# Will this change to a Trainium2 kernel pass its check?

The kernel runs 4 model parts in a row (deberta, vae, musicgen, opt350) on the 8 cores of one Trainium2 chip. It is written with Tile and Bass and kept as a source tree under src/, which a build step joins into one file. The check builds it, runs it in the instruction-level simulator with the race detector on, and compares the outputs with a reference. The source before the change passes.

## The change

~~~diff
--- a/src/deberta/attention.py
+++ b/src/deberta/attention.py
@@ -6,111 +6,143 @@
 LOWEST = -3.0e38
 UNITS = 5 * HEADS
 EARLY = 3
-V_AT = (0, 64, 192)
-def attend(k, d):
-    nc, arena = k.nc, k.arena
-    at = {name: {} for name in ("score", "top", "neg", "exp", "turn_a", "turn_b", "keep_a", "keep_b", "mix", "out")}
-    def score(u):
+STEPS = ("score", "top", "neg", "exp", "turn_a", "turn_b", "keep_a", "keep_b", "mix", "out", "turn_out", "send")
+class Attention:
+    def __init__(self, k, d, s):
+        self.k, self.d, self.nc, self.arena = k, d, k.nc, k.arena
+        self.pe, self.act, self.dve, self.pool = s.pe, s.act, s.dve, s.pool
+        self.window = s.dma["window"]
+        self.at = {name: {} for name in STEPS}
+    def scores(self, u):
+        return self.arena.bank(3 * (u % 2), 3)
+    def score(self, u):
         h, i = divmod(u, 5)
         p0 = 64 * (h % 2)
-        qT, kT = d.qT[h // 2][p0:p0 + 64, 128 * i:128 * i + 128], d.kT[h // 2][p0:p0 + 64, :]
+        qT, kT = self.d.qT[h // 2][p0:p0 + 64, 128 * i:128 * i + 128], self.d.kT[h // 2][p0:p0 + 64, :]
         if u > 1:
-            pe.after(dve, at["top"][u - 2])
+            self.pe.after(self.dve, self.at["top"][u - 2])
         if u > 5:
-            pe.after(dve, at["out"][u - 6])
-        ps = arena.bank(3 * (u % 2), 3)
+            self.pe.after(self.dve, self.at["out"][u - 6])
         for c0, c1 in ((0, 512), (512, 1024), (1024, 1280)):
-            mm = nc.tensor.matmul(ps[:, c0:c1], qT, kT[:, c0:c1], start=True, stop=True)
-        at["score"][u] = pe.up(mm)
-    def top(u):
+            mm = self.nc.tensor.matmul(self.scores(u)[:, c0:c1], qT, kT[:, c0:c1], start=True, stop=True)
+        self.at["score"][u] = self.pe.up(mm)
+    def top(self, u):
+        d, (h, i) = self.d, divmod(u, 5)
+        self.dve.after(self.pe, self.at["mix"][u - 4] if u > 3 else self.at["score"][u])
+        if u > 1:
+            self.dve.after(self.act, self.at["exp"][u - 2])
+        if u == 10:
+            self.dve.after(self.window)
+        win = d.win[h % 2][0][:] if i == 0 else d.win[h % 2][1][:, 1024 - 256 * i:1024 - 256 * i + TOKENS]
+        self.at["top"][u] = self.dve.up(self.nc.vector.tensor_tensor_reduce(
+            d.s[u % 2][:], self.scores(u)[:, 0:TOKENS], win, 1.0, LOWEST, ALU.add, ALU.max, d.small[:, u, 0:1]))
+    def negate(self, u):
+        small = self.d.small
+        self.pool.after(self.dve, self.at["top"][u])
+        self.at["neg"][u] = self.pool.up(self.nc.gpsimd.tensor_scalar(small[:, u, 1:2], small[:, u, 0:1], -1.0, None, ALU.mult))
+    def exp(self, u):
+        d = self.d
+        self.act.after(self.pool, self.at["neg"][u])
+        if u > 1:
+            self.act.after(self.pe, self.at["turn_b"][u - 2])
+        self.at["exp"][u] = self.act.up(self.nc.scalar.activation(
+            d.p[u % 2][:], d.s[u % 2][:], ACT.Exp, bias=d.small[:, u, 1:2], accum_out=d.small[:, u, 2:3]))
+    def turned(self, bank, n):
+        return self.arena.bank_bf(bank)[:, 0:128 * n].rearrange("p (a t) -> p a t", t=128)
+    def turn(self, u):
+        if u < UNITS:
+            self.pe.after(self.act, self.at["exp"][u])
+        if u > 0:
+            self.pe.after(self.dve, max(self.at["keep_a"].get(u - 1, 0), self.at["send"].get(u - 4, 0)))
+        if u < UNITS:
+            self.turn_blocks(u, "turn_a", self.turned(6, EARLY), 0)
+        if u >= 8:
+            self.turn_out(u - 3)
+        if u < UNITS:
+            if u > 0:
+                self.pe.after(self.act, self.at["keep_b"][u - 1])
+            self.turn_blocks(u, "turn_b", self.turned(7, 10 - EARLY), EARLY)
+    def turn_blocks(self, u, name, ps, first):
+        for r in range(ps.shape[1]):
+            block = self.d.p[u % 2][:, 128 * (first + r):128 * (first + r) + 128]
+            mm = self.nc.tensor.transpose(ps[:, r, :], block, self.k.consts.eye[:])
+        self.at[name][u] = self.pe.up(mm)
+    def turn_out(self, u):
         h, i = divmod(u, 5)
-        dve.after(pe, at["mix"][u - 4] if u > 3 else at["score"][u])
+        c0, p0 = (0, 0) if h == 1 else (128, 64)
+        self.pe.after(self.dve, self.at["out"][u])
+        ps = self.arena.bank_bf(6)[p0:128, 512:640]
+        self.at["turn_out"][u] = self.pe.up(self.nc.tensor.transpose(ps, self.d.mix[:, i, c0:c0 + 128 - p0], self.k.consts.eye[:]))
+    def keep_a(self, u):
+        self.dve.after(self.pe, self.at["turn_a"][u])
         if u > 1:
-            dve.after(act, at["exp"][u - 2])
-        if u == 10:
-            dve.after(window)
-        win = d.win[h % 2][0][:] if i == 0 else d.win[h % 2][1][:, 1024 - 256 * i:1024 - 256 * i + TOKENS]
-        at["top"][u] = dve.up(nc.vector.tensor_tensor_reduce(
-            d.s[u % 2][:], arena.bank(3 * (u % 2), 3)[:, 0:TOKENS], win, 1.0, LOWEST, ALU.add, ALU.max, d.small[:, u, 0:1]))
-    def negate(u):
-        pool.after(dve, at["top"][u])
-        at["neg"][u] = pool.up(nc.gpsimd.tensor_scalar(d.small[:, u, 1:2], d.small[:, u, 0:1], -1.0, None, ALU.mult))
-    def exp(u):
-        act.after(pool, at["neg"][u])
+            self.dve.after(self.pe, self.at["mix"][u - 2])
+        self.at["keep_a"][u] = self.dve.up(self.nc.vector.tensor_copy(self.d.pT[u % 2][:, 0:EARLY, :], self.turned(6, EARLY)))
+    def keep_b(self, u):
+        self.act.after(self.pe, self.at["turn_b"][u])
         if u > 1:
-            act.after(pe, at["turn_b"][u - 2])
-        at["exp"][u] = act.up(nc.scalar.activation(d.p[u % 2][:], d.s[u % 2][:], ACT.Exp, bias=d.small[:, u, 1:2]))
-    def turned(bank, n):
-        return arena.bank_bf(bank)[:, 0:128 * n].rearrange("p (a t) -> p a t", t=128)
-    def turn(u):
-        pe.after(act, at["exp"][u])
-        for name, bank, r0, r1 in (("a", 6, 0, EARLY), ("b", 7, EARLY, 10)):
-            if u > 0:
-                pe.after(dve if name == "a" else act, at["keep_" + name][u - 1])
-            ps = turned(bank, r1 - r0)
-            for r in range(r0, r1):
-                mm = nc.tensor.transpose(ps[:, r - r0, :], d.p[u % 2][:, 128 * r:128 * r + 128], k.consts.eye[:])
-            at["turn_" + name][u] = pe.up(mm)
-    def keep_a(u):
-        dve.after(pe, at["turn_a"][u])
-        if u > 1:
-            dve.after(pe, at["mix"][u - 2])
-        at["keep_a"][u] = dve.up(nc.vector.tensor_copy(d.pT[u % 2][:, 0:EARLY, :], turned(6, EARLY)))
-    def keep_b(u):
-        act.after(pe, at["turn_b"][u])
-        if u > 1:
-            act.after(pe, at["mix"][u - 2])
-        at["keep_b"][u] = act.up(nc.scalar.copy(d.pT[u % 2][:, EARLY:10, :], turned(7, 10 - EARLY)))
-    def mix(u):
-        h, c = u // 5, V_AT[u // 5]
-        pe.after(dve, at["keep_a"][u])
-        pe.after(act, at["keep_b"][u])
-        if u > 1:
-            pe.after(dve, at["out"][u - 2])
-        ps = arena.bank(3 * (u % 2) + 2)[:, 256:384]
+            self.act.after(self.pe, self.at["mix"][u - 2])
+        self.at["keep_b"][u] = self.act.up(self.nc.scalar.copy(self.d.pT[u % 2][:, EARLY:10, :], self.turned(7, 10 - EARLY)))
+    def mix(self, u):
+        d, h = self.d, u // 5
+        self.pe.after(self.dve, self.at["keep_a"][u])
+        self.pe.after(self.act, self.at["keep_b"][u])
+        if u > 3:
+            self.pe.after(self.dve, self.at["out"][u - 4])
         for r in range(10):
-            mm = nc.tensor.matmul(ps, d.v[:, r, c:c + 128], d.pT[u % 2][:, r, :], start=r == 0, stop=r == 9)
-        at["mix"][u] = pe.up(mm)
-    def out(u):
+            mm = self.nc.tensor.matmul(self.mixed(u), d.pT[u % 2][:, r, :], d.v[:, r, 64 * h:64 * h + 64], start=r == 0, stop=r == 9)
+        self.at["mix"][u] = self.pe.up(mm)
+    def mixed(self, u):
+        return self.scores(u)[:, TOKENS:TOKENS + 64]
+    def out(self, u):
+        d, (h, i) = self.d, divmod(u, 5)
+        inv = d.small[:, u, 3:4]
+        self.dve.after(self.act, self.at["exp"][u])
+        self.dve.up(self.nc.vector.reciprocal(inv, d.small[:, u, 2:3]))
+        self.dve.after(self.pe, self.at["mix"][u])
+        self.dve.after(self.dve)
+        self.at["out"][u] = self.dve.up(self.nc.vector.tensor_scalar(d.mix[:, i, 64 * h:64 * h + 64], self.mixed(u), inv, None, ALU.mult))
+    def send(self, u):
         h, i = divmod(u, 5)
-        rows, sums = (slice(0, 64), slice(64, 128)) if h == 0 else (slice(64, 128), slice(0, 64))
-        ps = backwards(arena.bank(3 * (u % 2) + 2)[:, 256:384])
-        to = (d.mixA if h < 2 else d.mixB)[rows]
+        rows = slice(0, 128) if h == 1 else slice(64, 128)
+        ps = backwards(self.arena.bank_bf(6)[rows, 512:640])
+        to = (self.d.mixA if h == 1 else self.d.mixB)[rows]
         to, q = (to[:, :, 0:16], 16) if i == 0 else (to[:, 2 * i - 2:2 * i, 16:80], 64)
-        dve.after(pe, at["mix"][u])
-        inv, view = d.inv[rows, u % 2, :], ps.rearrange("p (s q) -> p s q", q=q)
-        dve.up(nc.vector.reciprocal(inv, ps[sums]))
-        dve.after(dve)
-        at["out"][u] = dve.up(nc.vector.tensor_tensor(to, view[rows], inv.rearrange("p (s q) -> p s q", q=q), ALU.mult))
+        self.dve.after(self.pe, self.at["turn_out"][u])
+        self.at["send"][u] = self.dve.up(self.nc.vector.tensor_copy(to, ps.rearrange("p (s q) -> p s q", q=q)))
+def attend(k, d):
     with k.sections.open("d_attend", dma=("window",)) as s:
-        pe, act, dve, pool, window = s.pe, s.act, s.dve, s.pool, s.dma["window"]
-        score(0)
-        for tick in range(UNITS + 4):
-            if tick + 1 < UNITS:
-                score(tick + 1)
-            if tick < UNITS:
-                top(tick)
-                negate(tick)
-            if 1 <= tick < UNITS + 1:
-                exp(tick - 1)
+        a = Attention(k, d, s)
+        a.score(0)
+        for tick in range(UNITS + 5):
+            live = lambda back: 0 <= tick - back < UNITS
+            if live(-1):
+                a.score(tick + 1)
+            if live(0):
+                a.top(tick)
+                a.negate(tick)
+            if live(1):
+                a.exp(tick - 1)
             if tick == 5:
-                nc.sync.wait_ge(dve.sem, at["top"][4])
+                k.nc.sync.wait_ge(s.dve.sem, a.at["top"][4])
                 for dma in load_window(k, d, 2):
-                    window.up(dma, 16)
-            if 2 <= tick < UNITS + 2:
-                turn(tick - 2)
-            if 4 <= tick:
-                out(tick - 4)
-            if 2 <= tick < UNITS + 2:
-                keep_a(tick - 2)
-                keep_b(tick - 2)
-            if 3 <= tick < UNITS + 3:
-                mix(tick - 3)
-            if tick == 13:
-                dve.last(d.mixA)
-        dve.last(d.mixB, *d.s, *d.pT, d.small, d.inv, arena.psum, *d.win[0], *d.win[1])
-        act.last(*d.s, *d.p, *d.pT, d.small, arena.psum)
-        pool.last(d.small)
-        pe.last(*d.qT, *d.kT, *d.p, *d.pT, d.v, arena.psum, k.consts.eye)
-        window.last(*d.win[0])
+                    a.window.up(dma, 16)
+            if tick >= 2:
+                a.turn(tick - 2)
+            if live(4):
+                a.out(tick - 4)
+            if live(2):
+                a.keep_a(tick - 2)
+                a.keep_b(tick - 2)
+            if live(5) and tick - 5 >= 5:
+                a.send(tick - 5)
+            if live(3):
+                a.mix(tick - 3)
+            if tick == 14:
+                s.dve.last(d.mixA)
+        s.dve.last(d.mixB, d.mix, *d.s, *d.pT, d.small, k.arena.psum, *d.win[0], *d.win[1])
+        s.act.last(*d.s, *d.p, *d.pT, d.small, k.arena.psum)
+        s.pool.last(d.small)
+        s.pe.last(*d.qT, *d.kT, *d.p, *d.pT, d.v, d.mix, k.arena.psum, k.consts.eye)
+        a.window.last(*d.win[0])
 
--- a/src/deberta/plan.py
+++ b/src/deberta/plan.py
@@ -17,8 +17,9 @@
         self.kT = [at(f"d_kT{i}", [128, TOKENS], BF, o + 2_560 * i) for i in range(2)]
         o += 5_120
         self.qT = [at(f"d_qT{i}", [128, QUERIES], BF, o + 1_280 * i) for i in range(2)]
-        self.v = at("d_v", [128, TOKENS // 128, 320], BF, o + 2_560)
-        o += 8_960
+        self.v = at("d_v", [128, TOKENS // 128, 192], BF, o + 2_560)
+        self.mix = at("d_mix", [128, 5, 192], BF, o + 6_400)
+        o += 8_320
         self.win = [(at(f"d_winA{i}", [128, TOKENS], BF, o + 6_656 * i), at(f"d_winB{i}", [128, 2048], BF, o + 6_656 * i + 2_560)) for i in range(2)]
         o += 13_312
         self.pT = [at(f"d_pT{i}", [128, 10, 128], BF, o + 2_560 * i) for i in range(2)]
@@ -31,8 +32,7 @@
         o += 5_120
         self.small = at("d_small", [128, 15, 4], F32, o)
         self.b_v = at("d_bv", [128, 192], BF, o + 256)
-        self.inv = at("d_inv", [128, 2, 128], F32, o + 640)
-        o += 1_664
+        o += 640
         self.w_oA = at("d_w_oA", [128, 4, KB * 128], BF, o)
         self.w_oB = at("d_w_oB", [128, 2, KB * 128], BF, o + 6_144)
         o += 9_216
--- a/src/deberta/qkv.py
+++ b/src/deberta/qkv.py
@@ -6,8 +6,6 @@
     nc, bank = k.nc, k.arena.bank
     w_q, w_k, w_v = d.w_qkv
     n = 0
-    nc.gpsimd.memset(d.v[:, :, 64:128], 1.0)
-    nc.gpsimd.memset(d.v[:, :, 192:256], 1.0)
     for half, width in ((0, 128), (1, 64)):
         for c0, c1 in ((0, 512), (512, 1024), (1024, 1280)):
             ps = bank(n % 8)[0:width, 0:c1 - c0]
@@ -25,7 +23,5 @@
         ps = bank(n % 8)[:, 0:192]
         n += 1
         accumulate(nc, ps, [(d.xT[:, a, 128 * i:128 * i + 128], w_v[:, a, :]) for a in range(KB)])
-        heads = lambda t: t.rearrange("p (h e) -> p h e", e=64)
-        out = d.v[:, i, :].rearrange("p (h e) -> p h e", e=64)[:, 0:5:2, :]
-        nc.vector.tensor_tensor(out, heads(ps), heads(d.b_v[:]), ALU.add)
+        nc.vector.tensor_tensor(d.v[:, i, :], ps, d.b_v[:], ALU.add)
 
~~~

## Review

The diff rewrites attend in src/deberta/attention.py as a class with new waits and a new d.mix tile. Starting from that hunk: what does the old file import and define, such as backwards and load_window, and on what did each engine wait before the change?

~~~text
$ cat -n src/deberta/attention.py | sed -n '1,60p'
1	from concourse import mybir
2	from src.common.gemm import backwards
3	from src.deberta.config import HEADS, TOKENS
4	from src.deberta.load import load_window
5	ALU, ACT = mybir.AluOpType, mybir.ActivationFunctionType
6	LOWEST = -3.0e38
7	UNITS = 5 * HEADS
8	EARLY = 3
9	V_AT = (0, 64, 192)
10	def attend(k, d):
11	    nc, arena = k.nc, k.arena
12	    at = {name: {} for name in ("score", "top", "neg", "exp", "turn_a", "turn_b", "keep_a", "keep_b", "mix", "out")}
13	    def score(u):
14	        h, i = divmod(u, 5)
15	        p0 = 64 * (h % 2)
16	        qT, kT = d.qT[h // 2][p0:p0 + 64, 128 * i:128 * i + 128], d.kT[h // 2][p0:p0 + 64, :]
17	        if u > 1:
18	            pe.after(dve, at["top"][u - 2])
19	        if u > 5:
20	            pe.after(dve, at["out"][u - 6])
21	        ps = arena.bank(3 * (u % 2), 3)
22	        for c0, c1 in ((0, 512), (512, 1024), (1024, 1280)):
23	            mm = nc.tensor.matmul(ps[:, c0:c1], qT, kT[:, c0:c1], start=True, stop=True)
24	        at["score"][u] = pe.up(mm)
25	    def top(u):
26	        h, i = divmod(u, 5)
27	        dve.after(pe, at["mix"][u - 4] if u > 3 else at["score"][u])
28	        if u > 1:
29	            dve.after(act, at["exp"][u - 2])
30	        if u == 10:
31	            dve.after(window)
32	        win = d.win[h % 2][0][:] if i == 0 else d.win[h % 2][1][:, 1024 - 256 * i:1024 - 256 * i + TOKENS]
33	        at["top"][u] = dve.up(nc.vector.tensor_tensor_reduce(
34	            d.s[u % 2][:], arena.bank(3 * (u % 2), 3)[:, 0:TOKENS], win, 1.0, LOWEST, ALU.add, ALU.max, d.small[:, u, 0:1]))
35	    def negate(u):
36	        pool.after(dve, at["top"][u])
37	        at["neg"][u] = pool.up(nc.gpsimd.tensor_scalar(d.small[:, u, 1:2], d.small[:, u, 0:1], -1.0, None, ALU.mult))
38	    def exp(u):
39	        act.after(pool, at["neg"][u])
40	        if u > 1:
41	            act.after(pe, at["turn_b"][u - 2])
42	        at["exp"][u] = act.up(nc.scalar.activation(d.p[u % 2][:], d.s[u % 2][:], ACT.Exp, bias=d.small[:, u, 1:2]))
43	    def turned(bank, n):
44	        return arena.bank_bf(bank)[:, 0:128 * n].rearrange("p (a t) -> p a t", t=128)
45	    def turn(u):
46	        pe.after(act, at["exp"][u])
47	        for name, bank, r0, r1 in (("a", 6, 0, EARLY), ("b", 7, EARLY, 10)):
48	            if u > 0:
49	                pe.after(dve if name == "a" else act, at["keep_" + name][u - 1])
50	            ps = turned(bank, r1 - r0)
51	            for r in range(r0, r1):
52	                mm = nc.tensor.transpose(ps[:, r - r0, :], d.p[u % 2][:, 128 * r:128 * r + 128], k.consts.eye[:])
53	            at["turn_" + name][u] = pe.up(mm)
54	    def keep_a(u):
55	        dve.after(pe, at["turn_a"][u])
56	        if u > 1:
57	            dve.after(pe, at["mix"][u - 2])
58	        at["keep_a"][u] = dve.up(nc.vector.tensor_copy(d.pT[u % 2][:, 0:EARLY, :], turned(6, EARLY)))
59	    def keep_b(u):
60	        act.after(pe, at["turn_b"][u])
~~~

The diff calls arena.bank, arena.bank_bf, backwards, pe.after, dve.up and dve.last, and drops d.inv. Where in src are these helpers defined, and does any other file still read d.inv, d.v, d.mixA, d.mixB or d.small?

~~~text
$ grep -rnE 'def (bank|bank_bf|backwards|after|up|last|open|load_window|at|accumulate)\b|d\.inv|d\.v\b|\.mixA|\.mixB|d\.small|\.b_v' src
src/deberta/layer.py:15:    scatter(k.tc, d.gotA[:], d.mixA[:], "R p S t -> S p R t")
src/deberta/layer.py:16:    scatter(k.tc, d.gotB[64:128], d.mixB[64:128], "R p S t -> S p R t")
src/deberta/plan.py:27:        self.mixA = at("d_mixA", [128, 8, HALF], BF, o)
src/deberta/plan.py:28:        self.mixB = at("d_mixB", [128, 8, HALF], BF, o + 1_280)
src/deberta/plan.py:33:        self.b_v = at("d_bv", [128, 192], BF, o + 256)
src/deberta/attention.py:34:            d.s[u % 2][:], arena.bank(3 * (u % 2), 3)[:, 0:TOKENS], win, 1.0, LOWEST, ALU.add, ALU.max, d.small[:, u, 0:1]))
src/deberta/attention.py:37:        at["neg"][u] = pool.up(nc.gpsimd.tensor_scalar(d.small[:, u, 1:2], d.small[:, u, 0:1], -1.0, None, ALU.mult))
src/deberta/attention.py:42:        at["exp"][u] = act.up(nc.scalar.activation(d.p[u % 2][:], d.s[u % 2][:], ACT.Exp, bias=d.small[:, u, 1:2]))
src/deberta/attention.py:72:            mm = nc.tensor.matmul(ps, d.v[:, r, c:c + 128], d.pT[u % 2][:, r, :], start=r == 0, stop=r == 9)
src/deberta/attention.py:78:        to = (d.mixA if h < 2 else d.mixB)[rows]
src/deberta/attention.py:81:        inv, view = d.inv[rows, u % 2, :], ps.rearrange("p (s q) -> p s q", q=q)
src/deberta/attention.py:110:                dve.last(d.mixA)
src/deberta/attention.py:111:        dve.last(d.mixB, *d.s, *d.pT, d.small, d.inv, arena.psum, *d.win[0], *d.win[1])
src/deberta/attention.py:112:        act.last(*d.s, *d.p, *d.pT, d.small, arena.psum)
src/deberta/attention.py:113:        pool.last(d.small)
src/deberta/attention.py:114:        pe.last(*d.qT, *d.kT, *d.p, *d.pT, d.v, arena.psum, k.consts.eye)
src/deberta/load.py:10:    k.nc.scalar.dma_start(out=d.b_v[:], in_=k.ins["deberta_b_v"][:].unsqueeze(0).to_broadcast([128, 192]))
src/deberta/load.py:11:def load_window(k, d, h):
src/deberta/qkv.py:9:    nc.gpsimd.memset(d.v[:, :, 64:128], 1.0)
src/deberta/qkv.py:10:    nc.gpsimd.memset(d.v[:, :, 192:256], 1.0)
src/deberta/qkv.py:29:        out = d.v[:, i, :].rearrange("p (h e) -> p h e", e=64)[:, 0:5:2, :]
src/deberta/qkv.py:30:        nc.vector.tensor_tensor(out, heads(ps), heads(d.b_v[:]), ALU.add)
src/common/section.py:5:    def up(self, inst, by=1):
src/common/section.py:9:    def after(self, other, n=None):
src/common/section.py:11:    def last(self, *tensors):
src/common/section.py:19:    def open(self, name, dma=()):
src/common/arena.py:18:    def bank(self, i, n=1):
src/common/arena.py:20:    def bank_bf(self, i, n=1):
src/common/gemm.py:2:def accumulate(nc, out, pairs):
src/common/gemm.py:6:def backwards(ap, n=128):
~~~

The grep put up, after, last and open at src/common/section.py:5-19 and showed d.inv read in attention.py alone. Named hazards: d_mix bytes in plan.py, PSUM reuse of mixed(u) and bank 6, the max of two counts in turn, and engine order. What exactly do after and last wait for, and on which counts?

~~~text
$ cat -n src/common/section.py | sed -n '1,60p'
1	ENGINES = ("tensor", "scalar", "vector", "gpsimd", "sync")
2	class Steps:
3	    def __init__(self, engine, sem, done):
4	        self.engine, self.sem, self.done, self.n = engine, sem, done, 0
5	    def up(self, inst, by=1):
6	        inst.then_inc(self.sem, by)
7	        self.n += by
8	        return self.n
9	    def after(self, other, n=None):
10	        self.engine.wait_ge(other.sem, other.n if n is None else n)
11	    def last(self, *tensors):
12	        assert self.n, "nothing counted yet"
13	        self.done.setdefault((self.sem, self.n), []).extend(t if hasattr(t, "space") and hasattr(t, "ap") and not hasattr(t, "alloc_name") else t[:] for t in tensors)
14	class Sections:
15	    def __init__(self, tc, nc, sets=2):
16	        self.tc, self.nc, self.turn = tc, nc, 0
17	        self.sets = [{e: tc.alloc_semaphore(f"step_{e}_{i}") for e in ENGINES[:4]} for i in range(sets)]
18	        self.dma = {}
19	    def open(self, name, dma=()):
20	        sems = self.sets[self.turn % len(self.sets)]
21	        self.turn += 1
22	        for d in dma:
23	            if d not in self.dma:
24	                self.dma[d] = self.tc.alloc_semaphore(f"dma_{d}")
25	        return Section(self, name, sems, {d: self.dma[d] for d in dma})
26	class Section:
27	    def __init__(self, owner, name, sems, dma):
28	        self.done = {}
29	        self.guard = owner.tc.tile_critical(name=name, done=self.done)
30	        nc = owner.nc
31	        self.pe, self.act, self.dve, self.pool = (Steps(getattr(nc, e), sems[e], self.done) for e in ENGINES[:4])
32	        self.dma = {d: Steps(nc.sync, sem, self.done) for d, sem in dma.items()}
33	    def __enter__(self):
34	        self.guard.__enter__()
35	        return self
36	    def __exit__(self, *error):
37	        return self.guard.__exit__(*error)
~~~

after waits for one counter, an engine's or a DMA's, at a given count or at its count so far, and last files tensors under its own count so far, in section.py lines 9-13. From the plan.py hunk: what lies above and below d_v, d_mix and d_small, which tiles share those bytes, and does any offset depend on the removed d_inv or the old 8,960 step?

~~~text
$ cat -n src/deberta/plan.py | sed -n '1,60p'
1	from src.common.arena import BF, F32
2	from src.common.map import DEBERTA_DOWN, DEBERTA_TOKENS, DEBERTA_UP
3	from src.deberta.config import HALF, HB, KB, MINE, QUERIES, TOKENS
4	class Plan:
5	    def __init__(self, arena):
6	        at = arena.place
7	        self.w_up = at("d_w_up", [128, KB, HB * 128], BF, DEBERTA_UP)
8	        self.w_down = at("d_w_down", [128, HB, KB * 128], BF, DEBERTA_DOWN)
9	        o = DEBERTA_TOKENS
10	        self.xT = at("d_xT", [128, KB, TOKENS], BF, o)
11	        self.x = at("d_x", [128, TOKENS // 128, KB * 128], BF, o + 15_360)
12	        self.s = [at(f"d_s{i}", [128, TOKENS], F32, o + 15_360 + 5_120 * i) for i in range(2)]
13	        self.p = [at(f"d_p{i}", [128, TOKENS], BF, o + 25_600 + 2_560 * i) for i in range(2)]
14	        o += 30_720
15	        self.w_qkv = [at(f"d_w_{n}", [128, KB, 192], BF, o + 2_304 * i) for i, n in enumerate("qkv")]
16	        o += 6_912
17	        self.kT = [at(f"d_kT{i}", [128, TOKENS], BF, o + 2_560 * i) for i in range(2)]
18	        o += 5_120
19	        self.qT = [at(f"d_qT{i}", [128, QUERIES], BF, o + 1_280 * i) for i in range(2)]
20	        self.v = at("d_v", [128, TOKENS // 128, 320], BF, o + 2_560)
21	        o += 8_960
22	        self.win = [(at(f"d_winA{i}", [128, TOKENS], BF, o + 6_656 * i), at(f"d_winB{i}", [128, 2048], BF, o + 6_656 * i + 2_560)) for i in range(2)]
23	        o += 13_312
24	        self.pT = [at(f"d_pT{i}", [128, 10, 128], BF, o + 2_560 * i) for i in range(2)]
25	        self.xqT = at("d_xqT", [128, KB, QUERIES], BF, o)
26	        o += 7_680
27	        self.mixA = at("d_mixA", [128, 8, HALF], BF, o)
28	        self.mixB = at("d_mixB", [128, 8, HALF], BF, o + 1_280)
29	        self.gotA = at("d_gotA", [128, 8, HALF], BF, o + 2_560)
30	        self.gotB = at("d_gotB", [128, 8, HALF], BF, o + 3_840)
31	        o += 5_120
32	        self.small = at("d_small", [128, 15, 4], F32, o)
33	        self.b_v = at("d_bv", [128, 192], BF, o + 256)
34	        self.inv = at("d_inv", [128, 2, 128], F32, o + 640)
35	        o += 1_664
36	        self.w_oA = at("d_w_oA", [128, 4, KB * 128], BF, o)
37	        self.w_oB = at("d_w_oB", [128, 2, KB * 128], BF, o + 6_144)
38	        o += 9_216
39	        self.xoT = at("d_xoT", [128, KB, MINE], BF, o)
40	        self.end = o + 1_920
41	        o = DEBERTA_TOKENS
42	        self.z = at("d_z", [128, KB, MINE], F32, o)
43	        self.work = at("d_work", [128, KB, MINE], F32, o + 3_840)
44	        self.x1 = at("d_x1", [128, KB, MINE], F32, o + 7_680)
45	        self.sq = at("d_sq", [128, KB, MINE], BF, o + 11_520)
46	        self.x1b = at("d_x1b", [128, KB, MINE], BF, o + 13_440)
47	        o += 15_360
48	        self.hid = at("d_hid", [128, HB, MINE], BF, o)
49	        self.stat = at("d_stat", [128, MINE], F32, o + 7_680)
50	        self.y0T = at("d_y0T", [128, KB, MINE], BF, o + 8_320)
51	        self.y0 = at("d_y0", [HALF, 2, KB * 128], BF, o + 10_240)
~~~

After the plan.py hunk d_v with 10 by 192 bf16 takes 3,840 bytes, so d_mix at 6,400 follows it and ends at 8,320; d_small and d_bv end at 640. These tiles do not overlap one another, but later tiles move down. From arena.place and arena.bank_bf: how are placement, overlap and PSUM banks treated?

~~~text
$ cat -n src/common/arena.py | sed -n '1,50p'
1	from concourse import mybir
2	BF, F32 = mybir.dt.bfloat16, mybir.dt.float32
3	SIZE = 212_736
4	BANK = 512
5	class Arena:
6	    def __init__(self, tc, stack):
7	        self.nc = tc.nc
8	        self.base = -(-self.nc.sbuf_base // 64) * 64
9	        slack = self.base - self.nc.sbuf_base
10	        stack.enter_context(self.nc.sbuf_tensor("arena", [128, SIZE + slack], mybir.dt.uint8))
11	        self.psum = stack.enter_context(self.nc.psum_tensor("psum", [128, 8 * BANK], F32))
12	    def place(self, name, shape, dtype, offset):
13	        width = mybir.dt.size(dtype) if hasattr(mybir.dt, "size") else {BF: 2, F32: 4}[dtype]
14	        for n in shape[1:]:
15	            width *= n
16	        assert offset % 32 == 0 and 0 <= offset and offset + width <= SIZE, (name, offset, width)
17	        return self.nc.alloc_sbuf_tensor_at(name, shape, dtype, offset=self.base + offset)
18	    def bank(self, i, n=1):
19	        return self.psum[:, i * BANK:(i + n) * BANK]
20	    def bank_bf(self, i, n=1):
21	        return self.bank(i, n).bitcast(BF)
~~~

arena.py lines 4-21 make a bank 512 float32 words, so 512:640 in bf16 of bank 6 lies inside it but beside turn_a's 0:384. The diff lets turn_out write bank 6 while keep_a may read it; keep_a waits for turn_a(u) and, for u above 1, mix(u-2). Does the race rule count PSUM by byte or by bank?

~~~text
$ grep -rnE '(same|whole|one|per|2 ?KB?|shared?|entire|different).{0,40}\bbanks?\b|\bbanks?\b.{0,50}(race|conflict|collid|collision|same time|at once|concurren|fatal|overlap|granular)' docs
(library or docs, not printed)
~~~

The docs grep says bank by quadrant, whatever the bytes, in memories/02-psum.md near lines 183-206. By the diff, turn_out(T-5) stands on PE between turn_a(T-2) and turn_b(T-2), while keep_a(T-2) waits for turn_a(T-2) and mix(T-4). What does that page count as a conflict, and does it exempt transposes or disjoint columns?

~~~text
$ cat -n docs/trainium-docs/memories/02-psum.md | sed -n '164,228p'
(library or docs, not printed)
~~~

The psum page, line 206, says the race detector raises PsumBankConflict when two engines access the same bank and quadrant with nothing ordering them, whichever bytes they touch. Does lib show the detector's rule, and what do transpose and accum_out demand of the diff's 64-column turn_out and of exp?

~~~text
$ grep -rnE 'PsumBankConflict|def transpose\(|narrow transpose|accum_out.*(overwrit|accumulat|add|initial|zero)|transpose.*(assert|partition.*(64|offset|start))' lib/concourse
(library or docs, not printed)
~~~

The grep named race_detector.pyi line 44 for PsumBankConflict and bass_primitives_rust.pyi line 732 for transpose. From race_detector.pyi: which ordering and which granularity does the detector apply?

~~~text
$ cat -n lib/concourse/race_detector.pyi | sed -n '1,75p'
(library or docs, not printed)
~~~

race_detector.pyi lines 44-49 confirm the bank and quadrant rule, reads included, bytes irrelevant. The tiles moved down in plan.py, whose end feeds line 40, and backwards on a bf16 view in gemm.py line 6 remain open from earlier lines. Which addresses does src fix around DEBERTA_TOKENS, and what does backwards do?

~~~text
$ grep -rnE 'DEBERTA_|\.end\b|backwards|AP\(|ap\.ap|ap\.offset|::-1|\[-1, n\]' src
src/opt350/attention.py:26:    diagonal = bass.AP(flat.tensor, flat.offset, [flat.ap[0], [2 * B + 2, B], [1, 2]])
src/main.py:2:from src.deberta.config import SPEC as DEBERTA_SPEC
src/main.py:6:    return {**DEBERTA_SPEC, **MUSICGEN_SPEC, **OPT_SPEC}
src/deberta/plan.py:2:from src.common.map import DEBERTA_DOWN, DEBERTA_TOKENS, DEBERTA_UP
src/deberta/plan.py:7:        self.w_up = at("d_w_up", [128, KB, HB * 128], BF, DEBERTA_UP)
src/deberta/plan.py:8:        self.w_down = at("d_w_down", [128, HB, KB * 128], BF, DEBERTA_DOWN)
src/deberta/plan.py:9:        o = DEBERTA_TOKENS
src/deberta/plan.py:40:        self.end = o + 1_920
src/deberta/plan.py:41:        o = DEBERTA_TOKENS
src/deberta/attention.py:2:from src.common.gemm import backwards
src/deberta/attention.py:77:        ps = backwards(arena.bank(3 * (u % 2) + 2)[:, 256:384])
src/deberta/load.py:15:    yield k.nc.sync.dma_start(out=a[:], in_=bass.AP(bias, row + 1040 - k.parity * 16, [[32, 8], [1, 16], [1, TOKENS]]))
src/deberta/load.py:16:    yield k.nc.sync.dma_start(out=b[:], in_=bass.AP(bias, row + 64 - k.parity * 64, [[128, 2], [1, 64], [1, 2048]]))
src/deberta/load.py:45:    nc.vector.tensor_copy(d.xqT[:, :, 0:128].rearrange("p a (s q) -> p a s q", q=16), bass.AP(t, first.offset, [part, [TOKENS, KB], [32, 8], [1, 16]]))
src/deberta/load.py:47:    nc.vector.tensor_copy(d.xqT[:, :, 128:QUERIES].rearrange("p a (s q) -> p a s q", q=64), bass.AP(t, rest.offset, [part, [TOKENS, KB], [128, 8], [1, 64]]))
src/deberta/qkv.py:2:from src.common.gemm import accumulate, backwards
src/deberta/qkv.py:22:            out = backwards(d.qT[half][0:width, c0:c1])
src/common/gemm.py:6:def backwards(ap, n=128):
src/common/gemm.py:7:    (part, p), (step, count) = ap.ap
src/common/gemm.py:9:    return bass.AP(ap.tensor, ap.offset + step * (n - 1), [[part, p], *runs, [-step, n]])
src/common/map.py:6:DEBERTA_UP = VAE_WEIGHTS + 40_960
src/common/map.py:7:VAE_WORK = DEBERTA_UP
src/common/map.py:8:DEBERTA_DOWN = DEBERTA_UP + 36_864
src/common/map.py:9:OPT_WEIGHTS = DEBERTA_DOWN
src/common/map.py:10:DEBERTA_TOKENS = DEBERTA_DOWN + 36_864
src/common/map.py:11:DEBERTA_HEADS = DEBERTA_TOKENS + 30_720
src/common/map.py:12:MUSICGEN_WEIGHTS = DEBERTA_HEADS
src/common/map.py:13:MUSICGEN_DOWN = DEBERTA_TOKENS
src/common/map.py:14:OPT_TURNED = DEBERTA_TOKENS + 8_192
~~~

gemm.py line 9 rebuilds an AP from ap.tensor and ap.offset, so the send view of bank_bf depends on what bitcast makes of tensor; map.py lines 6-14 fix bases that the diff leaves alone. Does bitcast give a handle of the new element type, with offset counted in it, or would the rebuilt AP fall back to float32?

~~~text
$ grep -rnE bitcast lib/concourse
(library or docs, not printed)
~~~

The grep shows tensor_handle.pyi line 47 giving a bitcast handle and ap.pyi line 86 an AP, without saying which tensor that AP holds. It decides whether backwards keeps bf16 for send. In ap.pyi, does an AP carry its own dtype, or take it from its tensor?

~~~text
$ cat -n lib/concourse/ap.pyi | sed -n '1,80p'
(library or docs, not printed)
~~~

ap.pyi lines 26-47 give the AP constructor no dtype argument, so its dtype likely comes from the bitcast tensor and send keeps bf16. Left open: the activation's accum_out rule and the 64-column transpose to partition 64. Does the race detector report bank 6, or does another check stop the kernel first?

## Verdict

1. The change takes sums from exp's accum_out, divides into d_mix, and adds turn_out, a PE transpose into bank 6, columns 512:640, read by send.
2. Memory: plan.py puts d_v at 2,560 for 3,840 bytes, d_mix at 6,400 for 1,920, the next tile at 8,320. Closed.
3. mix(u) rewrites what out(u-2) reads, though it waits for out(u-4). It also waits for keep_a(u), which follows out(u-2) on DVE in the same tick. Closed.
4. turn_a and turn_out overwrite bank 6 after max(keep_a(u-1), send(u-4)) on one DVE counter, covering both earlier readers. Closed.
5. Waits name counts already issued in program order, so no cycle appears. Closed. accum_out and the 64-column transpose stay open, weighed as less likely.
6. Before, bank 6 held turn_a's output, and keep_a waited for turn_a. Now at tick 10 PE runs turn_a(8), turn_out(5), turn_b(8), while DVE's keep_a(8) waits for turn_a(8) and mix(6). turn_out(5) waits for out(5), issued a tick earlier. Neither waits for the other, so the write of columns 512:640 and the read of 0:384 are unordered in one bank and the same quadrants.
7. race_detector.pyi lines 44-49 and the psum page, line 206, report this whatever the bytes. Result: PsumBankConflict, a data race.

Forecast: data race.

## The check

~~~text
tile_stack_deberta_vae_musicgen_opt350.py: 36 modules, 1225 lines
E   concourse.bass_interp.WorkerRaceCondition: Worker process crashed during simulation: 1 (exit code 1), 2 (exit code 1), 3 (exit code 1), 4 (exit code 1), 5 (exit code 1), 6 (exit code 1), 7 (exit code 1), 8 (exit code 1)
E   Worker 1 raised bass_rust.PsumBankConflict: PSUM bank conflict (core 0): DVE READ(psum) and the earlier PE WRITE(psum) both use PSUM bank 6, partitions 0-31, and nothing orders them: the earlier instruction is PE instruction #558 and engine DVE is only synchronized with PE instructions through #557. Two engines may not access one 2048-byte PSUM bank within the same 32-partition quadrant at the same time, reads included and whether or not their bytes overlap (here partitions 0-127 on PE and 0-127 on DVE): the bank is one single-ported RAM per partition and the hardware does not arbitrate. On trn2 the NEFF runs to completion and NRT reports TRAINIUM_NC_ERROR_TYPE_PSUM_COLLISION (NRT_EXEC_COMPLETED_WITH_ERR, code 1004), a colliding read can return corrupted data and a colliding Activation or DVE write is mostly dropped; measured for every pairing of a PE write, an Activation read or write and a DVE read or write in one block, clean across quadrants and across banks. Order the two with a semaphore wait, or put them on different banks. (neuron-cc's scheduler fences such pairs, in a pa
E   Prior Instruction I-962 :  PE Matmult wait:S[step_vector_0]>=29 out=[dt.bfloat16@psum_set+6656:[[8192, 128], [1, 128]]] in=[dt.bfloat16@timed_kernel/eye_95_set:[[128, 128], [1, 128]], dt.bfloat16@timed_kernel/d_mix_121_set:[[960, 128], [1, 128]]] start_tensor_calc=True stop_tensor_calc=True is_transpose=True tile_size=(128, 128) tile_position=(0, 0)  update:S[step_tensor_0]++1 layer=timed_kernel
E   Current Instruction I-978 : DVE TensorCopy wait:S[step_tensor_0]>=34 out=[dt.bfloat16@timed_kernel/d_pT0_126_set:[[1280, 128], [1, 384]]] in=[dt.bfloat16@psum_set+6144:[[8192, 128], [1, 384]]]  update:S[step_vector_0]++1 layer=timed_kernel
E   Prior WRITE AP: PhysicalAccessPattern(ap=[[8192, 128], [1, 128]], offset=6656, dtype=dt.bfloat16, dynamic_ap_info=None, memref='psum', memsetref='psum_set', shape_register=None, bass_ap=None)
E   Current READ AP: PhysicalAccessPattern(ap=[[8192, 128], [1, 384]], offset=6144, dtype=dt.bfloat16, dynamic_ap_info=None, memref='psum', memsetref='psum_set', shape_register=None, bass_ap=None)
E   Prior Instruction Traceback:
E     File "test_sim_stack_deberta_vae_musicgen_opt350.py", line 1161, in test_tile_stack_deberta_vae_musicgen_opt350
E       _rtest()
E     File "test_sim_stack_deberta_vae_musicgen_opt350.py", line 867, in test_tile_stack_deberta_vae_musicgen_opt350
E       _ret = tile_stack_deberta_vae_musicgen_opt350_kernel(tc, ins, outs)
E     File "src/main.py:8, in tile_stack_deberta_vae_musicgen_opt350_kernel
E       schedule__run(tc, ins, outs)
E     File "src/schedule.py:52, in schedule__run
E       deberta_layer__run(k, d)
E     File "src/deberta/layer.py:14, in deberta_layer__run
E       deberta_attention__attend(k, d)
E     File "src/deberta/attention.py:131, in deberta_attention__attend
E       a.turn(tick - 2)
E     File "src/deberta/attention.py:60, in turn
E       self.turn_out(u - 3)
E     File "src/deberta/attention.py:75, in turn_out
E       self.at["turn_out"][u] = self.pe.up(self.nc.tensor.transpose(ps, self.d.mix[:, i, c0:c0 + 128 - p0], self.k.consts.eye[:]))
E   Current Instruction Traceback:
E     File "test_sim_stack_deberta_vae_musicgen_opt350.py", line 1161, in test_tile_stack_deberta_vae_musicgen_opt350
E       _rtest()
E     File "test_sim_stack_deberta_vae_musicgen_opt350.py", line 867, in test_tile_stack_deberta_vae_musicgen_opt350
E       _ret = tile_stack_deberta_vae_musicgen_opt350_kernel(tc, ins, outs)
E     File "src/main.py:8, in tile_stack_deberta_vae_musicgen_opt350_kernel
E       schedule__run(tc, ins, outs)
E     File "src/schedule.py:52, in schedule__run
E       deberta_layer__run(k, d)
E     File "src/deberta/layer.py:14, in deberta_layer__run
E       deberta_attention__attend(k, d)
E     File "src/deberta/attention.py:135, in deberta_attention__attend
E       a.keep_a(tick - 2)
E     File "src/deberta/attention.py:80, in keep_a
E       self.at["keep_a"][u] = self.dve.up(self.nc.vector.tensor_copy(self.d.pT[u % 2][:, 0:deberta_attention__EARLY, :], self.turned(6, deberta_attention__EARLY)))
E   (The other workers' errors are in this exception's `raised`, and on stderr.)
1 failed
~~~

## Finding the cause

The run stopped on PsumBankConflict in bank 6: PE transpose #558, turn_out, writes, and DVE, where keep_a reads, is synchronized with PE only through #557. Before the patch, the accum_out question from the exp line stays open: do the docs say whether the activation overwrites or adds onto accum_out?

~~~text
$ grep -rnE 'accum_out|accumulator.*(zero|reset|clear)' docs/trainium-docs/engines/03-scalar-engine.md
(library or docs, not printed)
~~~

That page's line 17 lists accum_out as an argument of activation without a rule on its former contents. The question stays open, and it decides whether d.small column 2 may be unwritten when exp adds to it. Does the stub say that the activation starts its sum anew?

~~~text
$ grep -rnE 'accum_out|accumulator_cmd|ZeroAccumulate|acc_flags' lib/concourse/bass_primitives_rust.pyi
(library or docs, not printed)
~~~

The message puts turn_out at attention.py line 75 and keep_a at line 80. Which waits do turn, turn_out and keep_a hold in the changed source?

~~~text
$ cat -n src/deberta/attention.py | sed -n '48,118p'
48	        self.at["exp"][u] = self.act.up(self.nc.scalar.activation(
49	            d.p[u % 2][:], d.s[u % 2][:], ACT.Exp, bias=d.small[:, u, 1:2], accum_out=d.small[:, u, 2:3]))
50	    def turned(self, bank, n):
51	        return self.arena.bank_bf(bank)[:, 0:128 * n].rearrange("p (a t) -> p a t", t=128)
52	    def turn(self, u):
53	        if u < UNITS:
54	            self.pe.after(self.act, self.at["exp"][u])
55	        if u > 0:
56	            self.pe.after(self.dve, max(self.at["keep_a"].get(u - 1, 0), self.at["send"].get(u - 4, 0)))
57	        if u < UNITS:
58	            self.turn_blocks(u, "turn_a", self.turned(6, EARLY), 0)
59	        if u >= 8:
60	            self.turn_out(u - 3)
61	        if u < UNITS:
62	            if u > 0:
63	                self.pe.after(self.act, self.at["keep_b"][u - 1])
64	            self.turn_blocks(u, "turn_b", self.turned(7, 10 - EARLY), EARLY)
65	    def turn_blocks(self, u, name, ps, first):
66	        for r in range(ps.shape[1]):
67	            block = self.d.p[u % 2][:, 128 * (first + r):128 * (first + r) + 128]
68	            mm = self.nc.tensor.transpose(ps[:, r, :], block, self.k.consts.eye[:])
69	        self.at[name][u] = self.pe.up(mm)
70	    def turn_out(self, u):
71	        h, i = divmod(u, 5)
72	        c0, p0 = (0, 0) if h == 1 else (128, 64)
73	        self.pe.after(self.dve, self.at["out"][u])
74	        ps = self.arena.bank_bf(6)[p0:128, 512:640]
75	        self.at["turn_out"][u] = self.pe.up(self.nc.tensor.transpose(ps, self.d.mix[:, i, c0:c0 + 128 - p0], self.k.consts.eye[:]))
76	    def keep_a(self, u):
77	        self.dve.after(self.pe, self.at["turn_a"][u])
78	        if u > 1:
79	            self.dve.after(self.pe, self.at["mix"][u - 2])
80	        self.at["keep_a"][u] = self.dve.up(self.nc.vector.tensor_copy(self.d.pT[u % 2][:, 0:EARLY, :], self.turned(6, EARLY)))
81	    def keep_b(self, u):
82	        self.act.after(self.pe, self.at["turn_b"][u])
83	        if u > 1:
84	            self.act.after(self.pe, self.at["mix"][u - 2])
85	        self.at["keep_b"][u] = self.act.up(self.nc.scalar.copy(self.d.pT[u % 2][:, EARLY:10, :], self.turned(7, 10 - EARLY)))
86	    def mix(self, u):
87	        d, h = self.d, u // 5
88	        self.pe.after(self.dve, self.at["keep_a"][u])
89	        self.pe.after(self.act, self.at["keep_b"][u])
90	        if u > 3:
91	            self.pe.after(self.dve, self.at["out"][u - 4])
92	        for r in range(10):
93	            mm = self.nc.tensor.matmul(self.mixed(u), d.pT[u % 2][:, r, :], d.v[:, r, 64 * h:64 * h + 64], start=r == 0, stop=r == 9)
94	        self.at["mix"][u] = self.pe.up(mm)
95	    def mixed(self, u):
96	        return self.scores(u)[:, TOKENS:TOKENS + 64]
97	    def out(self, u):
98	        d, (h, i) = self.d, divmod(u, 5)
99	        inv = d.small[:, u, 3:4]
100	        self.dve.after(self.act, self.at["exp"][u])
101	        self.dve.up(self.nc.vector.reciprocal(inv, d.small[:, u, 2:3]))
102	        self.dve.after(self.pe, self.at["mix"][u])
103	        self.dve.after(self.dve)
104	        self.at["out"][u] = self.dve.up(self.nc.vector.tensor_scalar(d.mix[:, i, 64 * h:64 * h + 64], self.mixed(u), inv, None, ALU.mult))
105	    def send(self, u):
106	        h, i = divmod(u, 5)
107	        rows = slice(0, 128) if h == 1 else slice(64, 128)
108	        ps = backwards(self.arena.bank_bf(6)[rows, 512:640])
109	        to = (self.d.mixA if h == 1 else self.d.mixB)[rows]
110	        to, q = (to[:, :, 0:16], 16) if i == 0 else (to[:, 2 * i - 2:2 * i, 16:80], 64)
111	        self.dve.after(self.pe, self.at["turn_out"][u])
112	        self.at["send"][u] = self.dve.up(self.nc.vector.tensor_copy(to, ps.rearrange("p (s q) -> p s q", q=q)))
113	def attend(k, d):
114	    with k.sections.open("d_attend", dma=("window",)) as s:
115	        a = Attention(k, d, s)
116	        a.score(0)
117	        for tick in range(UNITS + 5):
118	            live = lambda back: 0 <= tick - back < UNITS
~~~

The changed source shows keep_a at line 77 waiting for turn_a(u), with turn_out(u-3) standing between turn_a(u) and turn_b(u) at lines 58-64. The accum_out grep gave three parameter lines and no rule, so that stays open. Does a wait raised to turn_out(u-3) clear the bank 6 conflict, and does another fault follow?

PsumBankConflict in bank 6 names turn_out's transpose (attention.py line 75, columns 512:640) and keep_a's copy (line 80, columns 0:384). turn(8) issues turn_a(8), then turn_out(5), then turn_b(8) on PE (lines 58-64). keep_a(8) waits at line 77 for turn_a(8), which covers PE through #557; the transpose is #558. Line 79 asks for mix(6), step_tensor_0 at 34, which is older. In the other direction turn_out(5) waits for out(5), step_vector_0 at 29, which DVE issues one tick before keep_a(8). Different columns do not help, since the rule counts bank and quadrant. The line of the change that set it off is the turn_out call between the two turn_blocks calls, with keep_a's wait left as it was.

~~~diff
--- a/src/deberta/attention.py
+++ b/src/deberta/attention.py
@@ -74,7 +74,7 @@
         ps = self.arena.bank_bf(6)[p0:128, 512:640]
         self.at["turn_out"][u] = self.pe.up(self.nc.tensor.transpose(ps, self.d.mix[:, i, c0:c0 + 128 - p0], self.k.consts.eye[:]))
     def keep_a(self, u):
-        self.dve.after(self.pe, self.at["turn_a"][u])
+        self.dve.after(self.pe, max(self.at["turn_a"][u], self.at["turn_out"].get(u - 3, 0)))
         if u > 1:
             self.dve.after(self.pe, self.at["mix"][u - 2])
         self.at["keep_a"][u] = self.dve.up(self.nc.vector.tensor_copy(self.d.pT[u % 2][:, 0:EARLY, :], self.turned(6, EARLY)))
~~~

The check likely passes. keep_a(u) now follows turn_out(u-3), issued earlier in the same tick, and turn_out waits for an out of the tick before, so no cycle arises. The remaining doubt is the 64-column transpose for the third head and the start value of accum_out.

~~~text
tile_stack_deberta_vae_musicgen_opt350.py: 36 modules, 1225 lines
Relative error of output 0 in the simulator: 2.747e-03
Relative error of output 1 in the simulator: 3.647e-03
Relative error of output 2 in the simulator: 4.579e-03
Relative error of output 3 in the simulator: 8.920e-03
1 passed
~~~

## Why

In src/deberta/attention.py the change adds turn_out, a PE transpose into PSUM bank 6, columns 512:640, between turn_a and turn_b. keep_a, a DVE copy out of columns 0:384 of that bank, still waited for turn_a(u) and mix(u-2). In the failing run this synchronized DVE with PE through #557, while the transpose, turn_out(5), was #558; its own wait, step_vector_0 at 29, named out(5), issued a tick before keep_a(8). The detector raised PsumBankConflict although the columns differ. Raising keep_a's wait to the larger of turn_a(u) and turn_out(u-3), with nothing else altered, made the check pass.

In these runs, keep_a's read of bank 6 failed when its waits stopped short of a PE write to that bank in the same tick, and held when they covered each such write.

Read before the verdict: src/deberta/attention.py:1-60, src/common/section.py:1-60, src/deberta/plan.py:1-60, src/common/arena.py:1-50, docs/trainium-docs/memories/02-psum.md:164-228, lib/concourse/race_detector.pyi:1-75, lib/concourse/ap.pyi:1-80.
